# Will this change to a Trainium2 kernel pass its check?

The kernel runs 3 model parts in a row (whispe, codegen350, persimmon) on the 8 cores of one Trainium2 chip. It is written with Tile and Bass and kept as a source tree under src/, which a build step joins into one file. The check builds it, runs it in the instruction-level simulator with the race detector on, and compares the outputs with a reference. The source before the change passes.

## The change

~~~diff
--- a/src/common/finish.py
+++ b/src/common/finish.py
@@ -19,11 +19,12 @@
 def copy_rows(k, out, pair, rows):
     k.nc.vector.tensor_copy(out=out[rows, :WIDE], in_=pair[0][rows, 0, :])
     k.nc.scalar.copy(out=out[rows, WIDE:], in_=pair[1][rows, 0, :])
-def store(k, box, out, first, tiles, after=None):
+def store(k, box, out, first, tiles, after=None, last=False):
     view = out.rearrange("(j r t) c -> j t r c", r=8, t=SLICE)
     for i in range(tiles):
         rows = box[:, i * SLICE : (i + 1) * SLICE, :].rearrange("r t c -> t r c")
-        dma = k.nc.sync.dma_start(out=view[first + i], in_=rows, max_dma_last_dim=ROW)
+        queue = (k.nc.sync, k.nc.scalar)[i % 2 if last else 0]
+        dma = queue.dma_start(out=view[first + i], in_=rows, max_dma_last_dim=ROW)
         if after is not None:
             behind(k, dma, after, "keeps the queues free for an exchange")
 
--- a/src/common/norms.py
+++ b/src/common/norms.py
@@ -32,14 +32,20 @@
         self.mv = k.small.tile([PARTS, 1, 2], F32, name="ln_mv")
         moments_dve(k, self.halves, self.mv[rows, 0, :], rows)
         self.rstd = inverse_deviation(k, self.mv, rows)
-    def write(self, z):
+    def write(self, z, shared=True):
         k, rows, mean, rstd = self.k, self.rows, self.mv[self.rows, 0, 0:1], self.rstd[self.rows, :]
-        shift = k.small.tile([PARTS, 1], F32, name="ln_shift")
-        k.nc.vector.scalar_tensor_tensor(out=shift[rows, :], in0=mean, scalar=-1.0, in1=rstd, op0=ALU.mult, op1=ALU.mult)
-        k.nc.vector.tensor_scalar(
-            out=z[rows, :CHUNK], in0=self.halves[0], scalar1=mean, scalar2=rstd, op0=ALU.subtract, op1=ALU.mult
-        )
-        k.nc.scalar.activation(out=z[rows, CHUNK:], in_=self.halves[1], func=ACT.Identity, bias=shift[rows, :], scale=rstd)
+        if shared:
+            shift = k.small.tile([PARTS, 1], F32, name="ln_shift")
+            k.nc.vector.scalar_tensor_tensor(out=shift[rows, :], in0=mean, scalar=-1.0, in1=rstd, op0=ALU.mult, op1=ALU.mult)
+        for n in range(1 if shared else 2):
+            at = slice(CHUNK * n, CHUNK * (n + 1))
+            k.nc.vector.tensor_scalar(
+                out=z[rows, at], in0=self.halves[n], scalar1=mean, scalar2=rstd, op0=ALU.subtract, op1=ALU.mult
+            )
+        if shared:
+            k.nc.scalar.activation(
+                out=z[rows, CHUNK:], in_=self.halves[1], func=ACT.Identity, bias=shift[rows, :], scale=rstd
+            )
 def gain_bias(k, out, turned, gain, bias, engine):
     if engine == "act":
         k.nc.scalar.activation(out=out, in_=turned, func=ACT.Identity, bias=bias, scale=gain)
--- a/src/persimmon/finish.py
+++ b/src/persimmon/finish.py
@@ -11,5 +11,5 @@
     reduce_rows(k, pair, parts, ROWS, "p.bdn", (k["c.y"],), cols.start)
     copy_rows(k, y[:, cols], pair, ROWS)
     collect(k, k[f"e.p{half}"], y[ROWS, cols])
-    store(k, k[f"e.p{half}"], k.outs[2][:, cols], 0, TILES)
+    store(k, k[f"e.p{half}"], k.outs[2][:, cols], 0, TILES, last=half == 1)
 
--- a/src/persimmon/norm_in.py
+++ b/src/persimmon/norm_in.py
@@ -13,6 +13,7 @@
 def norm(k):
     RowNorm(k, k[f"c.total{ROWS.start}"], ROWS).write(k.take("p.z"))
 def send(k, bank):
-    own, to = k.take("p.zl"), hidden(k, "e.h1", 32)
-    turn_rows(k, "p_turn", bank, own, k["p.z"], ROWS, lambda half: k.exchange.gather_blocks(to, own[:], half))
+    own, to, flat = k.take("p.zl"), hidden(k, "e.h1", 32), "p r b c -> p r (b c)"
+    turn_rows(k, "p_turn", bank, own, k["p.z"], ROWS)
+    k.exchange.gather(to.rearrange(flat), own[:].rearrange("p b c -> p (b c)"))
 
--- a/src/schedule.py
+++ b/src/schedule.py
@@ -67,6 +67,7 @@
     p_norm.widen(k)
     w_out.prepare(k)
     fold = p_fold.Fold(k, 6)
+    warm(k, 5, 12)
     fold.step(4)
     w_out.project(k, w.LEAD, 2)
     fold.step(10)
@@ -76,10 +77,14 @@
     w_out.project(k, w.TRAIL, 0)
     fold.step(10)
     w_out.measure(k, w.TRAIL)
-    w_up.start(k, w.LEAD, "e.h0", 2, 2).run()
+    lead = w_up.start(k, w.LEAD, "e.h0", 2, 2)
+    lead.step(16)
+    lead.store()
+    lead.step(8)
+    w_out.send(k, w.TRAIL, 2, "e.h1", "w.hl1", shared=False)
+    lead.run()
+    w_out.keep(k, w.TRAIL)
     k.take("p.scaled")
-    w_out.send(k, w.TRAIL, 2, "e.h1", "w.hl1")
-    w_out.keep(k, w.TRAIL)
     k.stream.run_behind(p_plan.DOWN_LOADS[:2], k["w.arrived0"])
     w_down.run(k, LEAD, (0, 2, 4, 0))
     for j in LEAD:
--- a/src/whispe/out_proj.py
+++ b/src/whispe/out_proj.py
@@ -23,8 +23,8 @@
             nc.tensor.matmul(out, lhsT=mixg[:, r, :], rhs=wo[:, r, cols], start=False, stop=r == 7)
 def measure(k, rows):
     k.live[f"w.norm{rows.start}"] = RowNorm(k, k[f"w.sum{rows.start}"], rows)
-def send(k, rows, bank, landing, hl):
-    k[f"w.norm{rows.start}"].write(k["w.z"])
+def send(k, rows, bank, landing, hl, shared=True):
+    k[f"w.norm{rows.start}"].write(k["w.z"], shared)
     own, to = k.take(hl), hidden(k, landing, rows.stop - rows.start)
     turn_rows(k, "w_turn2", bank, own, k["w.z"], rows, lambda half: k.exchange.gather_blocks(to, own[:], half))
 def keep(k, rows):
~~~

## Review

The diff reorders src/schedule.py around w_up.start, w_out.send and w_out.keep, and adds warm(k, 5, 12). Which calls surround these hunks, and which bank numbers do the neighbouring calls pass?

~~~text
$ cat -n src/schedule.py | sed -n '30,109p'
30	    "c.attend", "c.up", "c.down", "w.last", "c.hand", "p.norm", "c.late", "p.up", "p.down", "p.finish", "end",
31	)
32	LEAD, TRAIL = range(4), range(4, 6)
33	C_LEAD, C_TRAIL = range(2, 4), range(2)
34	def shards():
35	    return {**w_plan.SHARDS, **c_plan.SHARDS, **p_plan.SHARDS}
36	def buffers(tables):
37	    weights = [*w_plan.WEIGHTS, *c_plan.WEIGHTS, *p_plan.WEIGHTS]
38	    return [*tables, *landing.BUFFERS, *weights, *w_plan.WORK, *c_plan.WORK, *p_plan.WORK]
39	def load(k):
40	    group = []
41	    w_norm.load(k)
42	    for one in (w_qkv.load, w_out.load, w_hand.load, c_norm.load, c_hand.load, p_finish.load):
43	        one(k, group)
44	    k.nc.scalar.preload_act_table_set(EXP_SET)
45	    k.stream.run(w_plan.LOADS[:3])
46	    k.stream.small(k.nc.sync, group)
47	    k.stream.run(w_plan.LOADS[3:] + c_plan.LOADS)
48	    for one in (w_up.load, c_up.load, p_up.load):
49	        one(k)
50	    w_attend.prepare(k)
51	    k.take_rows("w.xl", w.MINE)
52	    k.consts.late()
53	def fold_weights(k, blocks):
54	    for fb in blocks:
55	        p_fold.weights(k, fb)
56	def nothing():
57	    pass
58	def run(k):
59	    w_norm.run(k, w_qkv.Projections(k).step)
60	    k.stream.run(p_plan.UP_LOADS)
61	    k.local_rows(k["w.xl"], k.ins["whispe_x"], w.TILES)
62	    c_rotary.load(k)
63	    p_norm.load(k)
64	    w_attend.run(k)
65	    k.consts.selectors()
66	    c_rotary.tables(k)
67	    p_norm.widen(k)
68	    w_out.prepare(k)
69	    fold = p_fold.Fold(k, 6)
70	    fold.step(4)
71	    w_out.project(k, w.LEAD, 2)
72	    fold.step(10)
73	    w_out.measure(k, w.LEAD)
74	    w_out.send(k, w.LEAD, 4, "e.h0", "w.hl0")
75	    w_out.keep(k, w.LEAD)
76	    w_out.project(k, w.TRAIL, 0)
77	    fold.step(10)
78	    w_out.measure(k, w.TRAIL)
79	    w_up.start(k, w.LEAD, "e.h0", 2, 2).run()
80	    k.take("p.scaled")
81	    w_out.send(k, w.TRAIL, 2, "e.h1", "w.hl1")
82	    w_out.keep(k, w.TRAIL)
83	    k.stream.run_behind(p_plan.DOWN_LOADS[:2], k["w.arrived0"])
84	    w_down.run(k, LEAD, (0, 2, 4, 0))
85	    for j in LEAD:
86	        w_down.send(k, j)
87	    trail = w_up.start(k, w.TRAIL, "e.h1", 2, 4)
88	    trail.step(32)
89	    fold_weights(k, range(2, 6))
90	    trail.store()
91	    k.nc.scalar.preload_act_table_set(EXP_SET)
92	    k.take_rows("w.y", w.MINE)
93	    w_hand.total(k, w.LEAD, LEAD, 0)
94	    c_norm.norm(k)
95	    w_down.run(k, TRAIL, (2, 4))
96	    c_norm.send(k, 2)
97	    fold_weights(k, (6, 7, 0))
98	    w_hand.store(k, w.LEAD)
99	    c_attend.prepare(k)
100	    k.take_rows("c.y", c.MINE.stop)
101	    fold.step(8)
102	    fold.turn(5)
103	    warm(k, 5, 2)
104	    c_qkv.project(k, 3)
105	    k.stream.run_behind(p_plan.DOWN_LOADS[2:], k["c.arrived"])
106	    for j in TRAIL:
107	        w_down.send(k, j, k["c.arrived"])
108	    w_hand.to_rank0(k, w.LEAD)
109	    w_hand.to_output(k, w.LEAD, LEAD)
~~~

Lines 79-82 showed that the old w_up.start(...).run() with arguments 2, 2 finished before w_out.send with bank 2; the diff puts the send inside it. From the out_proj.py hunk: which tiles do project, measure, send and keep read and write?

~~~text
$ cat -n src/whispe/out_proj.py | sed -n '1,60p'
1	from src.common.landing import hidden, mixed
2	from src.common.norms import RowNorm
3	from src.common.params import add_row, columns, row
4	from src.common.transpose import BLOCKS, turn_rows
5	from src.common.types import ALU
6	from src.whispe.config import MINE
7	def load(k, group):
8	    row(k, "w.bo", k.ins["whispe_b_o"], group)
9	    columns(k, "w.gm", k.ins["whispe_g_m"], BLOCKS, group)
10	    columns(k, "w.bm", k.ins["whispe_b_m"], BLOCKS, group)
11	def prepare(k):
12	    k.take("w.z")
13	    for name in ("w.hi", "w.lo"):
14	        k.take_rows(name, MINE)
15	def project(k, rows, bank):
16	    nc, wo, mixg = k.nc, k["w.wo"], mixed(k, rows.start, rows.stop)
17	    k.live[f"w.sum{rows.start}"] = pair = k.banks.pair("w_out", bank)
18	    for half, ps in enumerate(pair):
19	        cols, out = slice(512 * half, 512 * (half + 1)), ps[rows, 0, :]
20	        add_row(k, out, "w.bo", cols, start=True, stop=False)
21	        nc.tensor.matmul(out, lhsT=k.consts.ident[:, rows], rhs=k["w.xl"][:, cols], start=False, stop=False)
22	        for r in range(8):
23	            nc.tensor.matmul(out, lhsT=mixg[:, r, :], rhs=wo[:, r, cols], start=False, stop=r == 7)
24	def measure(k, rows):
25	    k.live[f"w.norm{rows.start}"] = RowNorm(k, k[f"w.sum{rows.start}"], rows)
26	def send(k, rows, bank, landing, hl):
27	    k[f"w.norm{rows.start}"].write(k["w.z"])
28	    own, to = k.take(hl), hidden(k, landing, rows.stop - rows.start)
29	    turn_rows(k, "w_turn2", bank, own, k["w.z"], rows, lambda half: k.exchange.gather_blocks(to, own[:], half))
30	def keep(k, rows):
31	    for half, ps in enumerate(k[f"w.sum{rows.start}"]):
32	        cols, x = slice(512 * half, 512 * (half + 1)), ps[rows, 0, :]
33	        k.nc.scalar.copy(out=k["w.hi"][rows, cols], in_=x)
34	        k.nc.vector.tensor_tensor(out=k["w.lo"][rows, cols], in0=x, in1=k["w.hi"][rows, cols], op=ALU.subtract)
~~~

The diff calls w_up.start, lead.step, lead.store and lead.run, and warm, which no printed line defines yet. In which files under src are these functions and the bank helpers defined?

~~~text
$ grep -rnE 'def (start|step|store|run|warm|turn_rows|gather|gather_blocks|bank\w*|hidden|take|inverse_deviation|moments_dve)\b|^class |w_up' src
src/schedule.py:22:from src.whispe import ffn_up as w_up
src/schedule.py:48:    for one in (w_up.load, c_up.load, p_up.load):
src/schedule.py:58:def run(k):
src/schedule.py:79:    w_up.start(k, w.LEAD, "e.h0", 2, 2).run()
src/schedule.py:87:    trail = w_up.start(k, w.TRAIL, "e.h1", 2, 4)
src/common/transpose.py:5:def turn_rows(k, name, bank, out, z, rows, send=None):
src/common/transpose.py:15:def warm(k, bank, count):
src/common/landing.py:22:def hidden(k, name, rows):
src/common/kit.py:3:class Kit:
src/common/kit.py:16:    def take(self, name):
src/common/arena.py:6:class Buffer:
src/common/arena.py:35:class Arena:
src/common/arena.py:40:    def take(self, name):
src/common/banks.py:4:class Banks:
src/common/stream.py:5:class Load:
src/common/stream.py:9:class Stream:
src/common/stream.py:18:    def run(self, loads):
src/common/consts.py:5:class Consts:
src/common/finish.py:22:def store(k, box, out, first, tiles, after=None):
src/common/attention.py:5:class Attention:
src/common/ffn.py:7:class Up:
src/common/ffn.py:30:    def step(self, count):
src/common/ffn.py:33:    def store(self):
src/common/ffn.py:38:    def run(self):
src/common/exchange.py:3:class Exchange:
src/common/exchange.py:12:    def gather(self, dst, src, pattern="R p c -> S p R c"):
src/common/exchange.py:14:    def gather_blocks(self, dst, src, half):
src/common/pipeline.py:3:class Pipeline:
src/common/pipeline.py:8:    def run(self, name, operands, jobs):
src/common/norms.py:4:def moments_dve(k, chunks, mv, rows):
src/common/norms.py:19:def inverse_deviation(k, mv, rows):
src/common/norms.py:28:class RowNorm:
src/whispe/ffn_down.py:2:def run(k, tiles, banks):
src/whispe/ffn_up.py:8:def start(k, rows, landing, bank, group):
src/whispe/ffn_up.py:17:    return Up(k, "w_up", h, k["w.wup"], positions, bank, group, emit, before)
src/whispe/norm_in.py:40:def run(k, then):
src/whispe/hand_over.py:11:def store(k, rows):
src/whispe/plan.py:7:    "whispe_w_up": (None, AXES), "whispe_b_up": (AXES,), "whispe_w_down": (AXES, None),
src/whispe/plan.py:41:    Load("w.wup", whole, blocked("whispe_w_up")),
src/whispe/attend.py:35:def run(k):
(56 lines in all)
~~~

The definitions of project (lines 15-23) put the TRAIL sum in banks.pair at bank 0, and keep (lines 30-34) reads it; the grep put Up in src/common/ffn.py and class Banks in src/common/banks.py. What do step, store and run of Up do with the bank and group arguments?

~~~text
$ cat -n src/common/ffn.py | sed -n '1,60p'
1	from src.common.types import ALU, PARTS, SLICE
2	def scale_block(k, h, kb, gain, bias):
3	    at = h[:, :, kb, :]
4	    return k.nc.vector.tensor_scalar(
5	        out=at, in0=at, scalar1=gain[:, kb : kb + 1], scalar2=bias[:, kb : kb + 1], op0=ALU.mult, op1=ALU.add
6	    )
7	class Up:
8	    def __init__(self, k, name, h, w, hid, bank, group, emit, before=None):
9	        self.k, self.name, self.h, self.w, self.hid = k, name, h, w, hid
10	        self.bank, self.group, self.emit, self.before = bank, group, emit, before
11	        self.ready, self.products = [], self._products()
12	    def _products(self):
13	        k, h, n, group = self.k, self.h, 8 * self.h.shape[3], self.group
14	        per = 512 // n
15	        blocks = h.shape[2]
16	        for first in range(0, self.hid.shape[1], group):
17	            ps = [k.banks.f32(f"{self.name}{i}", self.bank + first // per + i) for i in range(group // per)]
18	            at = [ps[i // per][:, 0, n * (i % per) : n * (i % per + 1)] for i in range(group)]
19	            for kb in range(blocks):
20	                if self.before and first == 0:
21	                    self.before(kb)
22	                for i, m in enumerate(range(first, first + group)):
23	                    k.nc.tensor.matmul(
24	                        at[i], lhsT=self.w[:, kb, PARTS * m : PARTS * (m + 1)], rhs=h[:, :, kb, :],
25	                        start=kb == 0 and i % per == 0, stop=kb == blocks - 1, skip_group_check=per > 1,
26	                    )
27	                    if kb == blocks - 1 and i % per == per - 1:
28	                        self.ready += [(m - d, at[i - d]) for d in reversed(range(per))]
29	                    yield
30	    def step(self, count):
31	        for _ in range(count):
32	            next(self.products, None)
33	    def store(self):
34	        split = "p (s j t) -> p s j t"
35	        while self.ready:
36	            m, pre = self.ready.pop(0)
37	            self.emit(m, self.hid[:, m, :].rearrange("p (j s t) -> p s j t", s=8, t=SLICE), pre.rearrange(split, s=8, t=SLICE))
38	    def run(self):
39	        for _ in self.products:
40	            self.store()
41	        self.store()
~~~

The earlier grep put class Banks at line 4 of src/common/banks.py, and project and Up take their PSUM from it. How does it place a tile?

~~~text
$ cat -n src/common/banks.py | sed -n '1,40p'
1	from src.common.types import BF16, F32, PARTS
2	BANK = 2048
3	WIDE = 512
4	class Banks:
5	    def __init__(self, pool):
6	        self.pool = pool
7	    def f32(self, name, bank, count=1, parts=PARTS):
8	        assert 0 <= bank and bank + count <= 8
9	        return self.pool.tile([parts, count, WIDE], F32, offset=bank * BANK, name=name)
10	    def pair(self, name, bank):
11	        return [self.f32(f"{name}{n}", bank + n) for n in range(2)]
12	    def bf16(self, name, bank, shape):
13	        return self.pool.tile(list(shape), BF16, offset=bank * BANK, name=name)
~~~

The earlier grep put turn_rows at line 5 and warm at line 15 of src/common/transpose.py. Which banks do they take, and when does turn_rows call the send that src/persimmon/norm_in.py drops in the diff?

~~~text
$ cat -n src/common/transpose.py | sed -n '1,40p'
1	BLOCKS = 8
2	def turn(k, out, z, rows, block):
3	    src = z[rows, :].rearrange("t (p k) -> t k p", k=BLOCKS)[:, block, :]
4	    k.nc.tensor.matmul(out, lhsT=src, rhs=k.consts.ident[rows, rows], start=True, stop=True)
5	def turn_rows(k, name, bank, out, z, rows, send=None):
6	    n = rows.stop - rows.start
7	    for half in range(2):
8	        ps = k.banks.f32(name, bank + half)
9	        for i in range(BLOCKS // 2):
10	            turn(k, ps[:, 0, n * i : n * (i + 1)], z, rows, BLOCKS // 2 * half + i)
11	        at = slice(BLOCKS // 2 * half, BLOCKS // 2 * (half + 1))
12	        k.nc.vector.tensor_copy(out=out[:, at, :], in_=ps[:, 0, : n * BLOCKS // 2].rearrange("p (b t) -> p b t", t=n))
13	        if send:
14	            send(half)
15	def warm(k, bank, count):
16	    ps = k.banks.f32("warm", bank)
17	    for _ in range(count):
18	        k.nc.tensor.matmul(ps[:, 0, :], lhsT=k.consts.ones[:, :128], rhs=k.consts.ones[:], start=True, stop=True)
~~~

The earlier grep put gather at line 12 and gather_blocks at line 14 of src/common/exchange.py; the diff swaps one for the other in src/persimmon/norm_in.py. What shapes and semaphores does each use?

~~~text
$ cat -n src/common/exchange.py | sed -n '1,60p'
1	from src.common.order import behind
2	from src.common.types import GROUP
3	class Exchange:
4	    def __init__(self, kit, handle):
5	        self.kit, self.handle, self.left = kit, handle, list(handle.sems)
6	    def _send(self, dst, src, after=None, **how):
7	        sem = self.left.pop(0)
8	        inc = self.handle.remote_dma_broadcast_einops(dst, src, remote_sem=sem, **how)
9	        if after is not None:
10	            behind(self.kit, self.handle.last_trigger, after, "another exchange goes first")
11	        self.handle.wait_inc(sem, inc, acquire=[dst])
12	    def gather(self, dst, src, pattern="R p c -> S p R c"):
13	        self._send(dst, src, repeat=pattern)
14	    def gather_blocks(self, dst, src, half):
15	        n = src.shape[1] // 2
16	        at = slice(n * half, n * (half + 1))
17	        self._send(dst[:, :, at, :].rearrange("p r b c -> p r (b c)"), src[:, at, :].rearrange("p b c -> p (b c)"), repeat="R p c -> S p R c")
18	    def scatter(self, dst, src, pattern, after=None):
19	        self._send(dst, src, after, rearrange=pattern)
20	def open_exchange(tc, landings, sends):
21	    return tc.collective(replica_groups=GROUP, shared_outs=landings, sems=sends)
~~~

Line 17 of src/common/ffn.py places w_up tiles from bank, group and width, and transpose.py line 8 puts the turn at bank and bank+1; the open terms are the widths and hid. What do before and emit of start in src/whispe/ffn_up.py take, read and write?

~~~text
$ cat -n src/whispe/ffn_up.py | sed -n '1,40p'
1	from src.common.ffn import Up, scale_block
2	from src.common.landing import hidden
3	from src.common.params import tall_columns
4	from src.common.types import ACT
5	from src.whispe.config import HIDDEN
6	def load(k):
7	    tall_columns(k, "w.bup", k.ins["whispe_b_up"], HIDDEN // 128)
8	def start(k, rows, landing, bank, group):
9	    if "w.hid" not in k.live:
10	        k.take("w.hid")
11	    h = hidden(k, landing, rows.stop - rows.start)
12	    def emit(m, out, pre):
13	        k.nc.scalar.activation(out=out, in_=pre, func=ACT.Gelu_apprx_tanh, bias=k["w.bup"][:, m : m + 1])
14	    def before(kb):
15	        k.live[f"w.arrived{rows.start}"] = scale_block(k, h, kb, k["w.gm"], k["w.bm"])
16	    positions = k["w.hid"][:, :, 8 * rows.start : 8 * rows.stop]
17	    return Up(k, "w_up", h, k["w.wup"], positions, bank, group, emit, before)
~~~

The plan, whose loads the grep showed at line 41 of src/whispe/plan.py, should place w.hl1, w.z and w.wup. Which shapes and lifetimes do they have?

~~~text
$ cat -n src/whispe/plan.py | sed -n '1,75p'
1	from src.common.arena import Buffer
2	from src.common.stream import Load, blocked, tall, whole
3	from src.common.types import AXES, BF16
4	SHARDS = {
5	    "whispe_w_q": (None, AXES), "whispe_w_k": (None, AXES), "whispe_w_v": (None, AXES),
6	    "whispe_b_q": (AXES,), "whispe_b_k": (AXES,), "whispe_b_v": (AXES,),
7	    "whispe_w_up": (None, AXES), "whispe_b_up": (AXES,), "whispe_w_down": (AXES, None),
8	}
9	WEIGHTS = [
10	    Buffer("w.wq", (128, 8, 128), BF16, "start", "w.qkv"),
11	    Buffer("w.wk", (128, 8, 128), BF16, "start", "w.qkv"),
12	    Buffer("w.wv", (128, 8, 128), BF16, "start", "w.attend"),
13	    Buffer("w.wo", (128, 8, 1024), BF16, "start", "w.out"),
14	    Buffer("w.wup", (128, 8, 512), BF16, "start", "w.late"),
15	    Buffer("w.wdn", (128, 4, 1024), BF16, "start", "w.late"),
16	]
17	WORK = [
18	    Buffer("w.x", (128, 6, 1024), BF16, "start", "w.norm"),
19	    Buffer("w.xl", (128, 1024), BF16, "start", "w.out"),
20	    Buffer("w.junk", (128, 1024), BF16, "start", "w.norm"),
21	    Buffer("w.h", (128, 8, 768), BF16, "w.norm", "w.attend"),
22	    Buffer("w.q", (128, 2, 768), BF16, "start", "w.attend"),
23	    Buffer("w.k", (128, 2, 768), BF16, "start", "w.attend"),
24	    Buffer("w.v", (128, 2, 6, 128), BF16, "start", "w.attend"),
25	    Buffer("w.p", (128, 2, 2, 6, 256), BF16, "w.attend", "w.attend"),
26	    Buffer("w.mix", (128, 768), BF16, "w.attend", "w.out"),
27	    Buffer("w.hi", (128, 1024), BF16, "w.out", "w.last"),
28	    Buffer("w.lo", (128, 1024), BF16, "w.out", "w.last"),
29	    Buffer("w.z", (96, 1024), BF16, "w.out", "w.out"),
30	    Buffer("w.hl0", (128, 8, 64), BF16, "w.out", "w.late"),
31	    Buffer("w.hl1", (128, 8, 32), BF16, "w.out", "w.late"),
32	    Buffer("w.hid", (128, 4, 768), BF16, "w.up", "w.late"),
33	    *(Buffer(f"w.part{j}", (128, 1024), BF16, "w.down", "w.late") for j in range(6)),
34	    Buffer("w.y", (128, 1024), BF16, "w.hand", "c.late"),
35	]
36	LOADS = [
37	    Load("w.wk", whole, blocked("whispe_w_k")),
38	    Load("w.wq", whole, blocked("whispe_w_q")),
39	    Load("w.wv", whole, blocked("whispe_w_v")),
40	    Load("w.wo", whole, tall("whispe_w_o")),
41	    Load("w.wup", whole, blocked("whispe_w_up")),
42	    Load("w.wdn", whole, tall("whispe_w_down")),
43	]
~~~

banks.py showed that the bank number alone places PSUM tiles; the diff adds warm at bank 5 and moves a turn at bank 2. The exchange pops one semaphore per send (exchange.py line 7). Which lines of src place PSUM banks, name p.scaled, p.zl, w.hl1, e.h1, or count semaphores?

~~~text
$ grep -rnE 'banks\.|scaled|p\.zl|hl1|e\.h1|sems|SENDS|sends|open_exchange|exchange\.(gather|scatter)|Fold\(|arrived' src
src/main.py:7:from src.common.exchange import Exchange, open_exchange
src/main.py:29:        with open_exchange(tc, landing.allocate(k), landing.SENDS) as handle, tc.manual_schedule(engines=ORDERED):
src/schedule.py:69:    fold = p_fold.Fold(k, 6)
src/schedule.py:80:    k.take("p.scaled")
src/schedule.py:81:    w_out.send(k, w.TRAIL, 2, "e.h1", "w.hl1")
src/schedule.py:83:    k.stream.run_behind(p_plan.DOWN_LOADS[:2], k["w.arrived0"])
src/schedule.py:87:    trail = w_up.start(k, w.TRAIL, "e.h1", 2, 4)
src/schedule.py:105:    k.stream.run_behind(p_plan.DOWN_LOADS[2:], k["c.arrived"])
src/schedule.py:107:        w_down.send(k, j, k["c.arrived"])
src/schedule.py:142:    w_hand.to_output(k, w.TRAIL, TRAIL, k["p.arrived"])
src/schedule.py:143:    c_hand.to_output(k, c.LEAD, C_LEAD, k["p.arrived"])
src/common/transpose.py:8:        ps = k.banks.f32(name, bank + half)
src/common/transpose.py:16:    ps = k.banks.f32("warm", bank)
src/common/landing.py:6:    Buffer("e.h1", (128, 2048), BF16, "start", "end"),
src/common/landing.py:13:SENDS = 30
src/common/stream.py:12:        self.sems = [kit.tc.alloc_semaphore(f"stream{i}") for i in range(RING)]
src/common/stream.py:22:            sem = self.sems[self.count % RING]
src/common/finish.py:7:    k.exchange.scatter(got, part, "R (S t) c -> S (R t) c", after)
src/common/finish.py:18:    k.exchange.gather(box[:, :, :], rows, "R p c -> S R p c")
src/common/attention.py:23:        ps = k.banks.f32(f"{self.tag}_s", self._next("s"), self.wide)
src/common/attention.py:35:        ps = k.banks.f32(f"{self.tag}_row", self.banks["row"])
src/common/attention.py:44:        ps = k.banks.f32(f"{self.tag}_st", self._next("st"))
src/common/attention.py:63:        ps = k.banks.f32(f"{self.tag}_av", self.banks["av"])
src/common/ffn.py:17:            ps = [k.banks.f32(f"{self.name}{i}", self.bank + first // per + i) for i in range(group // per)]
src/common/exchange.py:5:        self.kit, self.handle, self.left = kit, handle, list(handle.sems)
src/common/exchange.py:20:def open_exchange(tc, landings, sends):
src/common/exchange.py:21:    return tc.collective(replica_groups=GROUP, shared_outs=landings, sems=sends)
src/common/pipeline.py:15:                pair = pairs_at.get(bank) or k.banks.pair(name, bank)
src/whispe/ffn_up.py:15:        k.live[f"w.arrived{rows.start}"] = scale_block(k, h, kb, k["w.gm"], k["w.bm"])
src/whispe/norm_in.py:28:    ps = k.banks.f32("w_turn", 4 + fb % 4)
src/whispe/hand_over.py:8:    k.live[f"w.total{rows.start}"] = pair = k.banks.pair("w_sum", bank)
src/whispe/plan.py:31:    Buffer("w.hl1", (128, 8, 32), BF16, "w.out", "w.late"),
src/whispe/out_proj.py:17:    k.live[f"w.sum{rows.start}"] = pair = k.banks.pair("w_out", bank)
src/whispe/out_proj.py:29:    turn_rows(k, "w_turn2", bank, own, k["w.z"], rows, lambda half: k.exchange.gather_blocks(to, own[:], half))
src/whispe/attend.py:22:    k.exchange.scatter(mixed(k, rows.start, rows.stop), src, "R p (S c) -> S p R c")
src/whispe/qkv.py:15:                self.ps[x] = k.banks.f32(f"w_{x}", half + 2 * i)
src/whispe/qkv.py:30:    ps = k.banks.f32("w_v", bank)
src/persimmon/ffn_up.py:9:    nc, z, split = k.nc, hidden(k, "e.h1", 32), "p (s j t) -> p s j t"
src/persimmon/ffn_up.py:12:        ps = [k.banks.f32("p_up", first // 2 + i) for i in range(2)]
src/persimmon/ffn_up.py:17:                k.live["p.arrived"] = nc.tensor.matmul(
(55 lines in all)
~~~

ffn_up.py closed the emit question (Gelu on ACT writes w.hid) and out_proj.py line 17 is the TRAIL pair at banks 0 and 1; plan.py gave lifetimes, not offsets. The source grep stopped short of 55 lines but showed SENDS = 30 at landing.py line 13. The merged p gather leaves a semaphore over: how does the collective in lib treat unused ones?

~~~text
$ grep -rnE '\bsems\b|_sems\b|unused|remote_sem' lib/concourse
(library or docs, not printed)
~~~

That grep in lib/concourse found pooled barrier and collective semaphores in bass.py but not the answer on an unused one, so it stays open. From the warm hunk and the RowNorm hunk: which remaining lines place PSUM tiles beside bank 5, allocate small tiles, and define the view that hidden returns?

~~~text
$ grep -rnE 'banks\.bf16|banks\.pair|self\.bank|tile_pool|small\.tile|\[:, : ?8 \*|k\[name\]|"p.scaled"|"p.zl"|"p.z"|warm\(|self\.halves|alloc|phase|return .*rearrange|"e\.p|ORDERED|CHUNK =|p_turn' src
src/main.py:13:ORDERED = {mybir.EngineType.PE, mybir.EngineType.Activation, mybir.EngineType.DVE, mybir.EngineType.Pool}
src/main.py:29:        with open_exchange(tc, landing.allocate(k), landing.SENDS) as handle, tc.manual_schedule(engines=ORDERED):
src/schedule.py:80:    k.take("p.scaled")
src/schedule.py:103:    warm(k, 5, 2)
src/common/params.py:12:    out = k.live[name] = k.small.tile(shape, dtype, name=name.replace(".", "_"), bufs=1)
src/common/transpose.py:15:def warm(k, bank, count):
src/common/landing.py:11:    "e.p0": (8, 32, 1024), "e.p1": (8, 32, 1024),
src/common/landing.py:14:def allocate(k):
src/common/landing.py:19:    return [k[b.name][:] for b in BUFFERS] + [k[name][:, :, :] for name in BOXES]
src/common/landing.py:21:    return k["e.mix"][:, 8 * lo : 8 * hi].rearrange("p (r c) -> p r c", r=8)
src/common/landing.py:23:    return k[name][:, : 64 * rows].rearrange("p (r b c) -> p r b c", r=8, b=8)
src/common/landing.py:25:    return k[name][:, at : at + width]
src/common/stream.py:12:        self.sems = [kit.tc.alloc_semaphore(f"stream{i}") for i in range(RING)]
src/common/stream.py:27:        k, sem = self.kit, self.kit.tc.alloc_semaphore("small_loads")
src/common/stream.py:33:    return lambda ins: ins[name].rearrange("(p k) n -> p k n", k=8)
src/common/stream.py:35:    return lambda ins: ins[name].rearrange("(m p) n -> p m n", p=128)
src/common/consts.py:13:        self.one = kit.small.tile([1, 1], F32, name="one", bufs=1)
src/common/consts.py:16:        self.eps = kit.small.tile([PARTS, 1], F32, name="eps", bufs=1)
src/common/consts.py:26:            self._where(k[name], ALU.is_ge, -sign, sign, NEG)
src/common/attention.py:4:CHUNK = 256
src/common/attention.py:7:        self.k, self.tag, self.tokens, self.causal, self.banks = k, tag, tokens, causal, dict(banks)
src/common/attention.py:15:        return self.banks[ring][at % len(self.banks[ring])]
src/common/attention.py:22:            self.nmax[c] = k.small.tile([PARTS, 2, 2], BF16, name=f"{self.tag}_nmax{c}", bufs=1)
src/common/attention.py:35:        ps = k.banks.f32(f"{self.tag}_row", self.banks["row"])
src/common/attention.py:63:        ps = k.banks.f32(f"{self.tag}_av", self.banks["av"])
src/common/attention.py:65:        rec = k.small.tile([PARTS, CHUNK], F32, name=f"{self.tag}_rec")
src/common/ffn.py:10:        self.bank, self.group, self.emit, self.before = bank, group, emit, before
src/common/ffn.py:17:            ps = [k.banks.f32(f"{self.name}{i}", self.bank + first // per + i) for i in range(group // per)]
src/common/pipeline.py:7:        self.sets = [[kit.tc.alloc_semaphore(f"pipe{i}_{x}") for x in names] for i in range(RING)]
src/common/pipeline.py:15:                pair = pairs_at.get(bank) or k.banks.pair(name, bank)
src/common/norms.py:3:CHUNK = 512
src/common/norms.py:6:    stats = k.small.tile([PARTS, len(chunks), 6], F32, name="ln_stats")
src/common/norms.py:12:    sums = k.small.tile([PARTS, 3], F32, name="ln_sums")
src/common/norms.py:20:    rstd = k.small.tile([PARTS, mv.shape[1]], F32, name="ln_rstd")
src/common/norms.py:31:        self.halves = [ps[rows, 0, :] for ps in pair]
src/common/norms.py:32:        self.mv = k.small.tile([PARTS, 1, 2], F32, name="ln_mv")
src/common/norms.py:33:        moments_dve(k, self.halves, self.mv[rows, 0, :], rows)
src/common/norms.py:37:        shift = k.small.tile([PARTS, 1], F32, name="ln_shift")
src/common/norms.py:40:            out=z[rows, :CHUNK], in0=self.halves[0], scalar1=mean, scalar2=rstd, op0=ALU.subtract, op1=ALU.mult
src/common/norms.py:42:        k.nc.scalar.activation(out=z[rows, CHUNK:], in_=self.halves[1], func=ACT.Identity, bias=shift[rows, :], scale=rstd)
(63 lines in all)
~~~

The last lines showed the 4-D view of hidden (landing.py line 23), small tiles at norms.py lines 6, 12, 20, 32 and 37, and PE, Activation, DVE and Pool in ORDERED (main.py line 13); they did not show the Fold banks. Does the changed kernel pass when run?

## Verdict

1. The change puts the TRAIL norm and turn inside LEAD's w_up, merges one p gather, adds warm, and moves one store DMA to the scalar queue.
2. PSUM: LEAD has h width 64, as w.hl0 has (plan.py 30), so n = 8*64 = 512 and per = 1. Group 0 uses banks 2, 3 and takes 8*2 = 16 steps; store then issues both Gelus. The next 8 steps use banks 4, 5. The turn takes banks 2, 3 (transpose.py 8), after those Gelus in program order.
3. keep reads the TRAIL sum at banks 0, 1 (schedule.py 76, out_proj.py 17). w_up stays in 2 to 5, and w_down with bank 0 comes after keep, so the sum survives.
4. DVE: all eight scale_block calls belong to group 0 and precede the z write, as before. Arrival of e.h0 therefore still precedes the e.h1 send, which opens no cycle.
5. shared=False writes both 512-column halves of z on DVE, same formula, no shift tile.
6. The p gather sends 8*32 columns to the contiguous view of landing.py 23 after both copies; one wait covers the whole view. The effect of a semaphore left of 30 is open, likely harmless.
7. Open: warm at bank 5 against Fold and attention banks, and offsets of p.scaled and w.hl1. w_out.send at bank 4 used 4, 5 during Fold before, and p.scaled is only taken later; likely harmless. The scalar store likely only shifts timing.

Forecast: passes.

## The check

~~~text
tile_stack_whispe_codegen350_persimmon.py: 43 modules, 1330 lines
Relative error of output 0 in the simulator: 3.462e-03
Relative error of output 1 in the simulator: 4.902e-03
Relative error of output 2 in the simulator: 5.745e-03
1 passed
~~~

## What the pass rests on

The changed kernel passed, which does not say what keeps it safe. The bank of the TRAIL turn, 2, against banks 4 and 5 of the half-finished w_up group is the choice to test. What do the library lines say of a new tile whose slot an older tile still holds?

~~~text
$ grep -rnE 'waiting for tile slot|tile slot|overlapping tile|implicit.*release|released? (when|once|after)|last (use|access)' lib/concourse/tile.py
(nothing)
~~~

That pattern matched nothing in lib/concourse/tile.py, so the rule for a still-held slot is open. Which files of docs or which comments speak of a pool tile's offset, its release, or a wait for its slot?

~~~text
$ grep -rnE '[Tt]ile.?slot|offset=.*pool|pool.*offset|release.*(tile|slot)|overlap.*(tile|release)' docs
(library or docs, not printed)
~~~

The page docs/trainium-docs/programming-models/02-tile.md lines 48-61 covers hand-placed tiles, and says overlapping ones get waits. When may an older overlapping tile still be used?

~~~text
$ cat -n docs/trainium-docs/programming-models/02-tile.md | sed -n '46,68p'
(library or docs, not printed)
~~~

Line 48 of that page says that, for tiles placed with offset=, a tile's first write is held until earlier-written tiles on its bytes have been used for the last time. With the TRAIL turn at bank 4, does the kernel stop at the build?

The TRAIL turn takes banks 2 and 3, whose w_up tiles lead.store() has already read. After lead.step(8) the w_up group in banks 4 and 5 has four of its eight kb done. With bank 4 the turn's first matmul would wait for the last use of that w_up tile, whose remaining matmuls come later in program order behind this same turn on PE, an engine in ORDERED (main.py line 13). Neither can start, so the scheduler should find a cycle at the build.

~~~diff
--- a/src/schedule.py
+++ b/src/schedule.py
@@ -81,7 +81,7 @@
     lead.step(16)
     lead.store()
     lead.step(8)
-    w_out.send(k, w.TRAIL, 2, "e.h1", "w.hl1", shared=False)
+    w_out.send(k, w.TRAIL, 4, "e.h1", "w.hl1", shared=False)
     lead.run()
     w_out.keep(k, w.TRAIL)
     k.take("p.scaled")
~~~

Likely a deadlock at the build from Tile's scheduler: the w_turn2 tile at bank 4 should wait for the release of a w_up tile whose last matmuls stand behind the turn on PE.

~~~text
tile_stack_whispe_codegen350_persimmon.py: 43 modules, 1330 lines
E   concourse.bass_interp.DeadlockException: Deadlock detected!
E   Tile p_wdn0_997 (needed by I-998, InstDMACopy from src/common/stream.py:16) is waiting for a slot of tag 'offset=33408 bytes=8192 bufs=1 align_bytes=32' of pool 'arena' (bufs=1); live tiles on the bytes of that tag's free slots: w_z_795.
E   Tile w_turn2_966 (needed by I-967, InstMatmult from src/common/transpose.py:4) is waiting for a slot of tag 'offset=8192 bytes=2048 bufs=1 align_bytes=32' of pool 'banks' (bufs=1); all of that tag's slots are held by w_up0_953.
E   If the tiles on a line above must be live at the same time, raise bufs= for their tag or give some of them another tag.
E   If tiles on the same bytes must be live at the same time, give one of them other bytes, for example with offset= or a larger ring window.
Core 0 deadlocked waiting for tile slot p_wdn0_997 (space=SB, bytes=1048576, tag=Some("offset=33408 bytes=8192 bufs=1 align_bytes=32_arena_95")) in I-998
Core 0 deadlocked waiting for tile slot w_turn2_966 (space=PSUM, bytes=262144, tag=Some("offset=8192 bytes=2048 bufs=1 align_bytes=32_banks_101")) in I-967
(cores stuck: [0]; every core's waits and its program are in check.log)
1 failed
~~~

## Why

In src/schedule.py the changed kernel issues w_out.send for TRAIL after lead.step(16), lead.store() and lead.step(8). The first w_up group fills banks 2 and 3, and lead.store() issues its Gelus; the second is half done in banks 4 and 5. The turn takes banks 2 and 3, and the kernel passed. With the send moved to bank 4, the build ended in a deadlock: w_turn2 waited for the slot at offset 8192, held by w_up0, whose remaining matmuls come in lead.run(), behind the turn on PE. The runs do not isolate warm, the merged p gather, the scalar-queue store, the z write on DVE or the later keep.

In these runs, the TRAIL turn held in banks whose w_up tiles had all their matmuls and Gelus issued before it, and failed in a bank whose w_up tile still had matmuls to come.

Read before the verdict: src/schedule.py:30-109, src/whispe/out_proj.py:1-60, src/common/ffn.py:1-60, src/common/banks.py:1-40, src/common/transpose.py:1-40, src/common/exchange.py:1-60, src/whispe/ffn_up.py:1-40, src/whispe/plan.py:1-75.
